# Will this change to a Trainium2 kernel pass its check?

The kernel runs 3 model parts in a row (granite350, mixerl, yuan) on the 8 cores of one Trainium2 chip. It is written with Tile and Bass and kept as a source tree under src/, which a build step joins into one file. The check builds it, runs it in the instruction-level simulator with the race detector on, and compares the outputs with a reference. The source before the change passes.

## The change

~~~diff
--- a/src/common/arena.py
+++ b/src/common/arena.py
@@ -2,7 +2,7 @@
 from src.common.isa import BANK, BF, F32, P
 CONSTS = {
     "ident": ((128,), BF), "mask": ((128,), BF), "mask_t": ((2, 128), BF), "ones": ((128,), F32), "neg": ((128,), F32),
-    "onesb": ((128,), BF), "negb": ((128,), BF), "half": ((8,), F32), "rows": ((128,), BF), "cols": ((45,), F32), "colb": ((16,), BF),
+    "half": ((8,), F32), "onesb": ((128,), BF), "negb": ((128,), BF), "rows": ((128,), BF), "cols": ((45,), F32), "colb": ((16,), BF),
 }
 GRANITE_W = {"g_wo": ((8, 128), BF), "g_wgu": ((8, 512), BF), "g_wd": ((2, 1024), BF)}
 MIXER_W = {"m_wtu": ((3, 512), BF), "m_wtd": ((4, 384), BF), "m_wup": ((8, 512), BF), "m_wdn": ((4, 1024), BF), "m_row": ((3, 128), BF), "m_vec": ((3, 128), BF)}
@@ -12,8 +12,8 @@
     "g_y": ((8, 128), BF), "m_y": ((3, 128), BF), "g_part": ((3, 1024), BF), "g_parts": ((3, 8, 128), BF),
 }
 GRANITE_FRONT = {
-    "g_x": ((8, 1024), BF), "g_wqkv": ((8, 256), BF), "g_gain": ((8,), BF), "g_ga": ((8,), F32), "g_cs": ((8, 2, 32), BF), "g_rstd": ((8,), F32), "g_junk": ((1024,), BF), "g_xt": ((2, 8, 128), BF), "g_ss": ((8,), F32), "g_csr": ((2, 2, 32), F32), "g_t1": ((3, 2, 32), F32), "g_t2": ((3, 2, 32), F32),
-    "g_qk": ((2, 192), BF), "g_q": ((8, 2, 128), BF), "g_k": ((1024,), BF), "g_v": ((8, 66), BF), "g_nmx": ((2, 2), F32),
+    "g_x": ((8, 1024), BF), "g_wqkv": ((8, 256), BF), "g_gain": ((8,), BF), "g_ga": ((8,), F32), "g_cs": ((8, 2, 32), BF), "g_rstd": ((8,), F32), "g_xt": ((3, 8, 128), BF), "g_ss": ((8,), F32), "g_csr": ((3, 2, 32), F32), "g_t1": ((3, 2, 32), F32), "g_t2": ((3, 2, 32), F32),
+    "g_qk": ((3, 192), BF), "g_q": ((8, 2, 128), BF), "g_k": ((1024,), BF), "g_v": ((8, 66), BF), "g_nmx": ((2, 2), F32),
     "g_nm": ((2,), BF), "g_p": ((8, 2, 128), BF), "g_rs": ((2,), F32), "g_mixn": ((128,), BF),
 }
 GRANITE_FFN = {
@@ -21,6 +21,7 @@
     "g_junk1": ((8, 128), BF), "g_x1": ((8, 65), F32), "g_x1g": ((3, 8, 65), F32), "g_hr": ((8,), F32), "g_cc": ((8,), F32),
     "g_th": ((256,), F32), "g_tmp": ((256,), F32), "g_hid": ((256,), BF), "g_hidt": ((2, 128), BF),
 }
+JUNK = {"y_w": YUAN_W["y_w"], "g_junk": ((1024,), BF)}
 MIXER = {
     "m_h2g": ((8, 210), F32), "m_h": ((3, 128), F32), "m_hb": ((3, 128), BF), "m_u": ((4, 128), BF), "m_mv": ((3, 2), F32), "m_rs": ((3,), F32), "m_sh": ((3,), F32),
     "m_x2": ((3, 128), F32), "m_xb": ((3, 128), BF), "m_h2t": ((210,), F32), "m_hid": ((4, 384), BF), "m_srow": ((512,), BF), "m_bcol": ((4,), F32),
@@ -37,11 +38,11 @@
 YUAN_OUT = {"y_y": ((2, 2, 128), BF), "y_yall0": ((2, 8, 128), BF), "y_yall1": ((2, 8, 128), BF)}
 LAYOUT = [
     ("consts", CONSTS, None), ("granite_w", GRANITE_W, None), ("mixer_w", MIXER_W, None), ("yuan_w", YUAN_W, None), ("kept", KEPT, None),
-    ("front", GRANITE_FRONT, None), ("ffn", GRANITE_FFN, None), ("mixer", MIXER, "front"), ("mixer_part", MIXER_PART, "front"), ("mixer_pre", MIXER_PRE, "front"), ("yuan", {**MIXER, **YUAN}, "front"), ("yuan_out", YUAN_OUT, "ffn"),
+    ("junk", JUNK, "yuan_w"), ("front", GRANITE_FRONT, None), ("ffn", GRANITE_FFN, None), ("mixer", MIXER, "front"), ("mixer_part", MIXER_PART, "front"), ("mixer_pre", MIXER_PRE, "front"), ("yuan", {**MIXER, **YUAN}, "front"), ("yuan_out", YUAN_OUT, "ffn"),
     ("yuan_parts", YUAN_PARTS, "mixer_w"),
 ]
 SIZE = {BF: 2, F32: 4}
-FRONT, PEAKS, WEIGHTS, MIXED, GATE = (0, 1), 2, (3, 4), 5, (6, 7)
+FRONT, PEAKS, WEIGHTS, MIXED, GATE = (0, 1, 6), 2, (3, 4), 5, (6, 7)
 TOKENS, HIDDEN, MIXED_UP = (0, 1), (0, 1, 2, 3), (4, 5)
 def bytes_of(shape, dtype):
     n = SIZE[dtype]
--- a/src/common/consts.py
+++ b/src/common/consts.py
@@ -3,14 +3,14 @@
 def emit(k, at, left):
     nc, t = k.nc, k.t
     pe, act, dve, pool = at
+    nc.vector.memset(t.half[:], -0.5).then_inc(k.dve, 1)
     nc.vector.memset(t.ones[:], 1.0).then_inc(k.dve, 1)
     nc.vector.memset(t.neg[:], FAR).then_inc(k.dve, 1)
-    nc.vector.wait_ge(k.dve, dve + 1)
+    nc.vector.wait_ge(k.dve, dve + 2)
     nc.vector.tensor_copy(t.onesb[:], t.ones[:]).then_inc(k.dve, 1)
-    nc.vector.wait_ge(k.dve, dve + 2)
+    nc.vector.wait_ge(k.dve, dve + 3)
     nc.vector.tensor_copy(t.negb[:], t.neg[:]).then_inc(k.dve, 1)
-    nc.vector.memset(t.half[:], -0.5).then_inc(k.dve, 1)
-    nc.gpsimd.wait_ge(k.dve, dve + 3)
+    nc.gpsimd.wait_ge(k.dve, dve + 4)
     nc.gpsimd.affine_select(out=t.ident[:], in_=t.onesb[:], pattern=[[-1, 128]], compare_op=A.is_equal, fill=0.0, base=0, channel_multiplier=1).then_inc(k.pool, 1)
     nc.gpsimd.wait_ge(k.dve, dve + 5)
     nc.gpsimd.affine_select(out=t.mask[:], in_=t.negb[:], pattern=[[1, 128]], compare_op=A.is_gt, fill=0.0, base=0, channel_multiplier=-1).then_inc(k.pool, 1)
--- a/src/common/rms.py
+++ b/src/common/rms.py
@@ -1,17 +1,17 @@
 from src.common.isa import A, X
 def inverse_root(k, at, x, out, eps):
-    nc = k.nc
+    g = k.nc.gpsimd
     pe, act, dve, pool = at
-    nc.vector.tensor_scalar(out=out, in0=x, scalar1=eps, scalar2=None, op0=A.add).then_inc(k.dve, 1)
-    nc.gpsimd.wait_ge(k.dve, dve + 1)
-    nc.gpsimd.tensor_tensor(out=out, in0=out, in1=k.t.half[:, 0 : out.shape[1]], op=A.pow).then_inc(k.pool, 1)
-    return pe, act, dve + 1, pool + 1
+    g.tensor_scalar(out=out, in0=x, scalar1=eps, scalar2=None, op0=A.add).then_inc(k.pool, 1)
+    g.wait_ge(k.pool, pool + 1)
+    g.tensor_tensor(out=out, in0=out, in1=k.t.half[:, 0 : out.shape[1]], op=A.pow).then_inc(k.pool, 1)
+    return pe, act, dve, pool + 2
 def scale(k, at, sums, out, eps, landed):
     nc = k.nc
     pe, act, dve, pool = at
     nc.vector.wait_ge(*landed)
     nc.vector.tensor_reduce(out=out, in_=sums, axis=X, op=A.add).then_inc(k.dve, 1)
-    nc.vector.wait_ge(k.dve, dve + 1)
+    nc.gpsimd.wait_ge(k.dve, dve + 1)
     return inverse_root(k, (pe, act, dve + 1, pool), out, out, eps)
 def gate_scales(k, at, sums, half_r, scale_u, eps, landed):
     pe, act, dve, pool = scale(k, at, sums, half_r, 4 * eps, landed)
--- a/src/granite350/front.py
+++ b/src/granite350/front.py
@@ -1,16 +1,17 @@
 from src.common import pe as group
 from src.common.arena import FRONT
-from src.common.isa import A, BF, P
-def turn(k, t, at, left):
-    nc, m = k.nc, k.t
+from src.common.isa import A, BF, F, P
+SLOT = (0, 1, 2, 0, 1, 0, 1, 0)
+def turn(k, t, on_act, at, left):
+    nc, m, s = k.nc, k.t, SLOT[t]
     pe, act, dve, pool = at
-    bank = FRONT[t % 2]
-    b, to = k.banks[bank][:].bitcast(BF), m.g_xt[:, t % 2].rearrange("p c n -> p (c n)")
+    bank = FRONT[s]
+    b, to = k.banks[bank][:].bitcast(BF), m.g_xt[:, s].rearrange("p c n -> p (c n)")
     nc.tensor.wait_ge(*left["ident"])
     nc.tensor.wait_ge(*left["bank", bank])
     nc.tensor.wait_ge(k.load[f"x{t}"], 16)
     group.turn(nc, b, [m.g_x[:, t, c::8] for c in range(8)], m.ident).then_inc(k.pe, 1)
-    if t % 2 == 0:
+    if not on_act:
         nc.vector.wait_ge(k.pe, pe + 1)
         nc.vector.tensor_copy(to, b).then_inc(k.dve, 1)
         left["x turned", t] = left["bank", bank] = (k.dve, dve + 1)
@@ -20,42 +21,46 @@
     left["x turned", t] = left["bank", bank] = (k.act, act + 1)
     return pe + 1, act + 1, dve, pool
 def project(k, t, at, left):
-    nc, m = k.nc, k.t
+    nc, m, s = k.nc, k.t, SLOT[t]
     pe, act, dve, pool = at
-    bank = FRONT[t % 2]
-    qkv = k.banks[bank][:, 0:256]
+    qkv = k.banks[FRONT[s]][:, 0:256]
     rstd = m.g_rstd[:, t : t + 1]
     nc.tensor.wait_ge(*left["x turned", t])
     for folded in left["w_qkv"]:
         nc.tensor.wait_ge(*folded)
-    group.product(nc, qkv, [(m.g_xt[:, t % 2, c], m.g_wqkv[:, c]) for c in range(8)]).then_inc(k.pe, 1)
+    group.product(nc, qkv, [(m.g_xt[:, s, c], m.g_wqkv[:, c]) for c in range(8)]).then_inc(k.pe, 1)
     nc.gpsimd.wait_ge(*left["rstd", t])
     nc.gpsimd.wait_ge(k.load["cs0" if t < 3 else "cs1"], 32)
-    nc.gpsimd.tensor_scalar(out=m.g_csr[:, t % 2], in0=m.g_cs[:, t], scalar1=rstd, scalar2=None, op0=A.mult).then_inc(k.pool, 1)
+    nc.gpsimd.tensor_scalar(out=m.g_csr[:, s], in0=m.g_cs[:, t], scalar1=rstd, scalar2=None, op0=A.mult).then_inc(k.pool, 1)
     nc.vector.wait_ge(k.pool, pool + 1)
     nc.vector.wait_ge(k.pe, pe + 1)
-    nc.vector.tensor_scalar(out=m.g_v[:, t, 0:64], in0=qkv[:, 192:256], scalar1=rstd, scalar2=None, op0=A.mult).then_inc(k.dve, 1)
     z = qkv[:, 0:192].rearrange("p (h s n) -> p h s n", h=3, s=2)
-    cos = m.g_csr[:, t % 2, 0:1].unsqueeze(1).broadcast_to([P, 3, 2, 32])
+    cos = m.g_csr[:, s, 0:1].unsqueeze(1).broadcast_to([P, 3, 2, 32])
     nc.vector.wait_ge(*left["rotation"])
     nc.vector.tensor_tensor(out=m.g_t1[:], in0=z, in1=cos, op=A.mult).then_inc(k.dve, 1)
-    sin = m.g_csr[:, t % 2, 1:2].broadcast_to([P, 3, 32])
-    for s in range(2):
-        nc.vector.scalar_tensor_tensor(out=m.g_t2[:, :, s], in0=z[:, :, 1 - s], scalar=2.0 * s - 1.0, in1=sin, op0=A.mult, op1=A.mult).then_inc(k.dve, 1)
-    nc.vector.wait_ge(k.dve, dve + 4)
-    nc.vector.tensor_tensor(out=m.g_qk[:, t % 2].rearrange("p (h s n) -> p h s n", h=3, s=2), in0=m.g_t1[:], in1=m.g_t2[:], op=A.add).then_inc(k.dve, 1)
-    left["v", t], left["rotated", t] = (k.dve, dve + 1), (k.dve, dve + 5)
-    left["rotation"] = left["rotated", t]
-    return pe + 1, act, dve + 5, pool + 1
+    sin = m.g_csr[:, s, 1:2].broadcast_to([P, 3, 32])
+    for half in range(2):
+        nc.vector.scalar_tensor_tensor(out=m.g_t2[:, :, half], in0=z[:, :, 1 - half], scalar=2.0 * half - 1.0, in1=sin, op0=A.mult, op1=A.mult).then_inc(k.dve, 1)
+    nc.vector.wait_ge(k.dve, dve + 3)
+    nc.vector.tensor_tensor(out=m.g_qk[:, s].rearrange("p (h s n) -> p h s n", h=3, s=2), in0=m.g_t1[:], in1=m.g_t2[:], op=A.add).then_inc(k.dve, 1)
+    left["bank read", t] = (k.dve, dve + 3)
+    left["rotated", t] = left["rotation"] = (k.dve, dve + 4)
+    return pe + 1, act, dve + 4, pool + 1
 def split(k, t, at, left):
-    nc, m = k.nc, k.t
+    nc, m, s = k.nc, k.t, SLOT[t]
     pe, act, dve, pool = at
-    bank = k.banks[FRONT[t % 2]][:].bitcast(BF)
+    b = k.banks[FRONT[s]]
+    bank = b[:].bitcast(BF)
+    nc.scalar.wait_ge(*left["rstd", t])
+    nc.scalar.wait_ge(*left["bank read", t])
+    nc.scalar.activation(out=m.g_v[:, t, 0:64], in_=b[:, 192:256], func=F.Copy, scale=m.g_rstd[:, t : t + 1]).then_inc(k.act, 1)
     nc.tensor.wait_ge(*left["rotated", t])
-    group.turn(nc, bank, [m.g_qk[:, t % 2, h * 64 : h * 64 + 64] for h in range(3)], m.ident).then_inc(k.pe, 1)
+    nc.tensor.wait_ge(k.act, act + 1)
+    group.turn(nc, bank, [m.g_qk[:, s, h * 64 : h * 64 + 64] for h in range(3)], m.ident).then_inc(k.pe, 1)
     nc.scalar.wait_ge(k.pe, pe + 1)
     nc.scalar.copy(m.g_q[0:64, t].rearrange("p h n -> p (h n)"), bank[0:64, 0:256]).then_inc(k.act, 1)
     nc.scalar.copy(m.g_k[0:64, t * P : t * P + P], bank[0:64, 256:384]).then_inc(k.act, 1)
-    left["qk", t] = left["bank", FRONT[t % 2]] = (k.act, act + 2)
-    return pe + 1, act + 2, dve, pool
+    left["v", t] = (k.act, act + 1)
+    left["qk", t] = left["bank", FRONT[s]] = (k.act, act + 3)
+    return pe + 1, act + 3, dve, pool
 
--- a/src/granite350/scales.py
+++ b/src/granite350/scales.py
@@ -10,7 +10,7 @@
     left["squares", t] = left["junk"] = (k.act, act + 1)
     return pe, act + 1, dve, pool
 def scales(k, t, at, left):
-    k.nc.vector.wait_ge(*left["squares", t])
+    k.nc.gpsimd.wait_ge(*left["squares", t])
     at = rms.inverse_root(k, at, k.t.g_ss[:, t : t + 1], k.t.g_rstd[:, t : t + 1], EPS)
     left["rstd", t] = (k.pool, at[3])
     return at
--- a/src/mixerl/channels.py
+++ b/src/mixerl/channels.py
@@ -36,15 +36,16 @@
     nc.vector.wait_ge(k.h2_in, exchange.PIECE)
     for i in range(TILES):
         nc.vector.bn_aggr(out=m.m_mv[:, i], in_=m.m_h2g[:, :, 192 + 6 * i : 198 + 6 * i]).then_inc(k.dve, 1)
+    nc.gpsimd.wait_ge(k.dve, dve + 3)
+    rms.inverse_root(k, at, m.m_mv[:, :, 1], m.m_rs[:], EPS)
     nc.vector.wait_ge(k.dve, dve + 3)
-    rms.inverse_root(k, (pe, act, dve + 3, pool), m.m_mv[:, :, 1], m.m_rs[:], EPS)
     nc.vector.tensor_tensor(out=m.m_nm[:], in0=m.m_sh[:], in1=m.m_mv[:, :, 0], op=A.subtract).then_inc(k.dve, 1)
-    nc.vector.wait_ge(k.pool, pool + 1)
+    nc.vector.wait_ge(k.pool, pool + 2)
     nc.vector.tensor_copy(m.m_rh[:, 0], m.m_rs[:]).then_inc(k.dve, 1)
-    nc.vector.wait_ge(k.dve, dve + 6)
+    nc.vector.wait_ge(k.dve, dve + 5)
     nc.vector.tensor_tensor(out=m.m_rh[:, 1], in0=m.m_rs[:], in1=m.m_rh[:, 0], op=A.subtract).then_inc(k.dve, 1)
-    left["m deviations"] = (k.dve, dve + 7)
-    return pe, act, dve + 7, pool + 1
+    left["m deviations"] = (k.dve, dve + 6)
+    return pe, act, dve + 6, pool + 2
 def rows(k, at, left):
     nc, m = k.nc, k.t
     pe, act, dve, pool = at
--- a/src/mixerl/norm.py
+++ b/src/mixerl/norm.py
@@ -15,13 +15,14 @@
     mean, var = m.m_mv[:, i, 0:1], m.m_mv[:, i, 1:2]
     nc.vector.wait_ge(k.stat_in[i], exchange.PIECE)
     nc.vector.bn_aggr(out=m.m_mv[:, i], in_=m.m_bg[:, i]).then_inc(k.dve, 1)
+    nc.gpsimd.wait_ge(k.dve, dve + 1)
+    rms.inverse_root(k, at, var, m.m_rs[:, i : i + 1], EPS)
     nc.vector.wait_ge(k.dve, dve + 1)
-    rms.inverse_root(k, (pe, act, dve + 1, pool), var, m.m_rs[:, i : i + 1], EPS)
     nc.vector.wait_ge(*left["m_vec"])
     nc.vector.scalar_tensor_tensor(out=m.m_h[:, i], in0=m.g_y[:, i], scalar=mean, in1=m.m_vec[:, 0], op0=A.subtract, op1=A.mult).then_inc(k.dve, 1)
     nc.vector.tensor_tensor(out=m.m_sh[:, i : i + 1], in0=mean, in1=columns.col(k, "b_td", i), op=A.add).then_inc(k.dve, 1)
-    left["centered", i], left["shift", i], left["deviation", i] = (k.dve, dve + 3), (k.dve, dve + 4), (k.pool, pool + 1)
-    return pe, act, dve + 4, pool + 1
+    left["centered", i], left["shift", i], left["deviation", i] = (k.dve, dve + 2), (k.dve, dve + 3), (k.pool, pool + 2)
+    return pe, act, dve + 3, pool + 2
 def scale(k, i, at, left):
     nc, m = k.nc, k.t
     nc.vector.wait_ge(*left["deviation", i])
--- a/src/order.py
+++ b/src/order.py
@@ -1,13 +1,13 @@
 ORDER = [
-    ("consts",), ("squares", 0), ("scales", 0), ("prepare",), ("turn", 0), ("squares", 1), ("turn", 1), ("project", 0), ("scales", 1), ("squares", 2),
-    ("split", 0), ("squares", 3), ("project", 1), ("turn", 2), ("split", 1), ("others",), ("scales", 2), ("peak", 0, 0), ("row", 0), ("turn", 3),
+    ("consts",), ("squares", 0), ("scales", 0), ("prepare",), ("turn", 0, 0), ("squares", 1), ("turn", 1, 1), ("project", 0), ("scales", 1), ("squares", 2),
+    ("split", 0), ("squares", 3), ("project", 1), ("turn", 2, 0), ("split", 1), ("others",), ("scales", 2), ("peak", 0, 0), ("row", 0), ("turn", 3, 1),
     ("peak", 1, 0), ("project", 2), ("row", 1), ("scales", 3), ("weights", 0), ("norm", 0), ("split", 2), ("squares", 4), ("project", 3),
-    ("scales", 4), ("mix", 0), ("peak", 2, 0), ("turn", 4), ("weights", 1), ("send", 0), ("squares", 5), ("norm", 1), ("peak", 2, 1), ("mix", 1),
-    ("split", 3), ("send", 1), ("scales", 5), ("row", 2), ("project", 4), ("weights", 2), ("turn", 5), ("norm", 2), ("peak", 3, 0), ("mix", 2),
-    ("split", 4), ("resid", 0), ("peak", 3, 1), ("project", 5), ("row", 3), ("clear", 0), ("send", 2), ("rturn", 0), ("resid", 1), ("turn", 6),
+    ("scales", 4), ("mix", 0), ("peak", 2, 0), ("turn", 4, 0), ("weights", 1), ("send", 0), ("squares", 5), ("norm", 1), ("peak", 2, 1), ("mix", 1),
+    ("split", 3), ("send", 1), ("scales", 5), ("row", 2), ("project", 4), ("weights", 2), ("turn", 5, 1), ("norm", 2), ("peak", 3, 0), ("mix", 2),
+    ("split", 4), ("resid", 0), ("peak", 3, 1), ("project", 5), ("row", 3), ("clear", 0), ("send", 2), ("rturn", 0), ("resid", 1), ("turn", 6, 0),
     ("peak", 4, 0), ("weights", 3), ("squares", 6), ("peak", 4, 1), ("split", 5), ("rturn", 1), ("peak", 4, 2), ("resid", 2), ("peak", 4, 3),
     ("squares", 7), ("scales", 6), ("norm", 3), ("project", 6), ("rturn", 2), ("row", 4), ("mix", 3), ("gate", 0), ("peak", 5, 0), ("weights", 4),
-    ("send", 3), ("hturn", 0), ("scales", 7), ("peak", 5, 1), ("norm", 4), ("turn", 7), ("down", 0), ("peak", 5, 2), ("split", 6), ("mix", 4),
+    ("send", 3), ("hturn", 0), ("scales", 7), ("peak", 5, 1), ("norm", 4), ("turn", 7, 1), ("down", 0), ("peak", 5, 2), ("split", 6), ("mix", 4),
     ("gate", 1), ("peak", 5, 3), ("project", 7), ("hturn", 1), ("row", 5), ("gate", 2), ("peak", 6, 0), ("split", 7), ("down", 1), ("peak", 6, 1),
     ("send", 4), ("hturn", 2), ("peak", 6, 2), ("clear", 1), ("diag", 0), ("fold", 0, 0, (6, 7)), ("fold", 0, 1, (6, 7)), ("down", 2), ("peak", 6, 3),
     ("weights", 5), ("norm", 5), ("clear", 2), ("clear", 3), ("add", 0), ("mstat", 0), ("diag", 1), ("fold", 1, 0, (6, 7)), ("fold", 1, 1, (6, 7)),
~~~

## Review

The change moves arena regions, gives FRONT a third bank 6, moves inverse_root to the gpsimd engine and moves the value scaling to the scalar engine. Where do the layout bases put "yuan_w" and the new "junk" region, and who else holds bank 6?

~~~text
$ cat -n src/common/arena.py | sed -n '1,80p'
1	from types import SimpleNamespace
2	from src.common.isa import BANK, BF, F32, P
3	CONSTS = {
4	    "ident": ((128,), BF), "mask": ((128,), BF), "mask_t": ((2, 128), BF), "ones": ((128,), F32), "neg": ((128,), F32),
5	    "onesb": ((128,), BF), "negb": ((128,), BF), "half": ((8,), F32), "rows": ((128,), BF), "cols": ((45,), F32), "colb": ((16,), BF),
6	}
7	GRANITE_W = {"g_wo": ((8, 128), BF), "g_wgu": ((8, 512), BF), "g_wd": ((2, 1024), BF)}
8	MIXER_W = {"m_wtu": ((3, 512), BF), "m_wtd": ((4, 384), BF), "m_wup": ((8, 512), BF), "m_wdn": ((4, 1024), BF), "m_row": ((3, 128), BF), "m_vec": ((3, 128), BF)}
9	YUAN_W = {"y_w": ((8, 1376), BF), "y_wd": ((6, 2048), BF), "y_stage": ((4, 1376), BF), "y_dg": ((2, 2, 128), BF)}
10	KEPT = {
11	    "m_bs": ((3, 6), F32), "m_bg": ((3, 8, 6), F32), "g_yall0": ((3, 1024), BF), "g_yall1": ((2, 1024), BF), "g_yall2": ((3, 1024), BF), "m_yall": ((3, 1024), BF),
12	    "g_y": ((8, 128), BF), "m_y": ((3, 128), BF), "g_part": ((3, 1024), BF), "g_parts": ((3, 8, 128), BF),
13	}
14	GRANITE_FRONT = {
15	    "g_x": ((8, 1024), BF), "g_wqkv": ((8, 256), BF), "g_gain": ((8,), BF), "g_ga": ((8,), F32), "g_cs": ((8, 2, 32), BF), "g_rstd": ((8,), F32), "g_junk": ((1024,), BF), "g_xt": ((2, 8, 128), BF), "g_ss": ((8,), F32), "g_csr": ((2, 2, 32), F32), "g_t1": ((3, 2, 32), F32), "g_t2": ((3, 2, 32), F32),
16	    "g_qk": ((2, 192), BF), "g_q": ((8, 2, 128), BF), "g_k": ((1024,), BF), "g_v": ((8, 66), BF), "g_nmx": ((2, 2), F32),
17	    "g_nm": ((2,), BF), "g_p": ((8, 2, 128), BF), "g_rs": ((2,), F32), "g_mixn": ((128,), BF),
18	}
19	GRANITE_FFN = {
20	    "g_xs": ((8, 128), BF), "g_mix": ((8, 128), BF), "g_mixg": ((3, 8, 128), BF), "g_x1n": ((8, 128), F32), "g_x1b": ((2, 128), BF),
21	    "g_junk1": ((8, 128), BF), "g_x1": ((8, 65), F32), "g_x1g": ((3, 8, 65), F32), "g_hr": ((8,), F32), "g_cc": ((8,), F32),
22	    "g_th": ((256,), F32), "g_tmp": ((256,), F32), "g_hid": ((256,), BF), "g_hidt": ((2, 128), BF),
23	}
24	MIXER = {
25	    "m_h2g": ((8, 210), F32), "m_h": ((3, 128), F32), "m_hb": ((3, 128), BF), "m_u": ((4, 128), BF), "m_mv": ((3, 2), F32), "m_rs": ((3,), F32), "m_sh": ((3,), F32),
26	    "m_x2": ((3, 128), F32), "m_xb": ((3, 128), BF), "m_h2t": ((210,), F32), "m_hid": ((4, 384), BF), "m_srow": ((512,), BF), "m_bcol": ((4,), F32),
27	    "m_rh": ((2, 3), BF), "m_nm": ((3,), BF), "m_nrow": ((384,), BF), "m_rows": ((384,), F32), "m_junk": ((2, 128), BF), "y_t": ((130,), F32), "y_g": ((8, 130), F32),
28	    "m_parts": ((3, 8, 128), BF),
29	}
30	MIXER_PART = {"m_part": ((3, 1024), BF)}
31	MIXER_PRE = {"m_h2g": MIXER["m_h2g"], "m_pre": ((2, 384), F32)}
32	YUAN = {
33	    "y_hr": ((2,), F32), "y_r": ((2,), F32), "y_rh": ((2, 2), BF), "y_rows": ((256,), F32), "y_gh": ((3, 256), F32), "y_th": ((3, 256), F32),
34	    "y_hid": ((6, 256), BF),
35	}
36	YUAN_PARTS = {"y_part": ((4, 1024), BF), "y_parts": ((4, 8, 128), BF)}
37	YUAN_OUT = {"y_y": ((2, 2, 128), BF), "y_yall0": ((2, 8, 128), BF), "y_yall1": ((2, 8, 128), BF)}
38	LAYOUT = [
39	    ("consts", CONSTS, None), ("granite_w", GRANITE_W, None), ("mixer_w", MIXER_W, None), ("yuan_w", YUAN_W, None), ("kept", KEPT, None),
40	    ("front", GRANITE_FRONT, None), ("ffn", GRANITE_FFN, None), ("mixer", MIXER, "front"), ("mixer_part", MIXER_PART, "front"), ("mixer_pre", MIXER_PRE, "front"), ("yuan", {**MIXER, **YUAN}, "front"), ("yuan_out", YUAN_OUT, "ffn"),
41	    ("yuan_parts", YUAN_PARTS, "mixer_w"),
42	]
43	SIZE = {BF: 2, F32: 4}
44	FRONT, PEAKS, WEIGHTS, MIXED, GATE = (0, 1), 2, (3, 4), 5, (6, 7)
45	TOKENS, HIDDEN, MIXED_UP = (0, 1), (0, 1, 2, 3), (4, 5)
46	def bytes_of(shape, dtype):
47	    n = SIZE[dtype]
48	    for d in shape:
49	        n *= d
50	    return (n + 31) // 32 * 32
51	def offsets():
52	    base, end, out = {}, 0, {}
53	    for region, tensors, on in LAYOUT:
54	        at = base[region] = end if on is None else base[on]
55	        for name, (shape, dtype) in tensors.items():
56	            out[name] = at
57	            at += bytes_of(shape, dtype)
58	        end = max(end, at)
59	    return out, end
60	def slab_of(nc):
61	    return nc.sbuf_tensor("slab", [P, offsets()[1] // 4], F32)
62	def open_slab(nc):
63	    table, size = offsets()
64	    start = nc.sbuf_base - size
65	    assert start % 32 == 0
66	    return SimpleNamespace(
67	        **{name: nc.alloc_sbuf_tensor_at(name, [P, *shape], dtype, offset=start + table[name])
68	           for name, (shape, dtype) in {name: x for _, tensors, _ in LAYOUT for name, x in tensors.items()}.items()})
69	def open_banks(nc):
70	    return [nc.alloc_psum_tensor(f"bank{i}", [P, BANK], F32) for i in range(8)]
~~~

The arena lines give g_junk the first 2048 bytes of y_wd, just behind y_w, and make FRONT share bank 6 with GATE, held by none of PEAKS, WEIGHTS or MIXED. How does schedule.py thread left, the counters and the order of steps?

~~~text
$ cat -n src/schedule.py | sed -n '1,75p'
1	from src import order, outputs
2	from src.common import consts, stream
3	from src.granite350 import attend, ffn, finish as granite_finish, front, output, plan as granite_plan, prepare, scales
4	from src.mixerl import channels, finish as mixer_finish, norm, plan as mixer_plan, prepare as mixer_prepare, tokens
5	from src.yuan import down, fold, gate, plan as yuan_plan
6	STEPS = {
7	    "consts": consts.emit, "clear": consts.clear, "home": outputs.send, "show": outputs.show,
8	    "prepare": prepare.fold, "others": prepare.others, "squares": scales.squares, "scales": scales.scales,
9	    "turn": front.turn, "project": front.project, "split": front.split,
10	    "peak": attend.peak, "row": attend.row, "weights": attend.weights, "norm": attend.norm, "mix": attend.mix,
11	    "send": output.send_mix, "resid": output.residual, "rturn": output.turn,
12	    "gate": ffn.gate, "hturn": ffn.turn, "down": ffn.down, "add": granite_finish.add,
13	    "mvec": mixer_prepare.spread, "mstat": norm.stats, "mcenter": norm.center, "mscale": norm.scale, "mup": tokens.up, "mdn": tokens.down,
14	    "mout": tokens.hand_out, "mprep": channels.prepare, "mdev": channels.deviations, "mrow": channels.rows, "mcup": channels.up, "mcor": channels.correct,
15	    "mbias": channels.add_bias, "mcdn": channels.down,
16	    "madd": mixer_finish.add, "mhand": mixer_finish.hand_over,
17	    "diag": fold.diagonals, "fold": fold.fold, "yscale": gate.scales, "yrow": gate.rows, "ygate": gate.gate, "yact": gate.activate, "yhid": gate.hidden,
18	    "ydn": down.down, "yadd": down.add,
19	}
20	def run(k):
21	    for load in granite_plan.loads(k):
22	        stream.issue(k, load)
23	    stream.trickle(k, mixer_plan.loads(k) + yuan_plan.loads(k), 500)
24	    left = {("bank", b): (k.pe, 0) for b in range(8)}
25	    left["junk"], left["rotation"] = (k.act, 0), (k.dve, 0)
26	    at = (0, 0, 0, 0)
27	    for what, *args in order.ORDER:
28	        at = STEPS[what](k, *args, at, left)
~~~

The complete order of steps fixes the sequence on each engine for the front, the gate and the later stages.

~~~text
$ cat -n src/order.py | sed -n '1,60p'
1	ORDER = [
2	    ("consts",), ("squares", 0), ("scales", 0), ("prepare",), ("turn", 0), ("squares", 1), ("turn", 1), ("project", 0), ("scales", 1), ("squares", 2),
3	    ("split", 0), ("squares", 3), ("project", 1), ("turn", 2), ("split", 1), ("others",), ("scales", 2), ("peak", 0, 0), ("row", 0), ("turn", 3),
4	    ("peak", 1, 0), ("project", 2), ("row", 1), ("scales", 3), ("weights", 0), ("norm", 0), ("split", 2), ("squares", 4), ("project", 3),
5	    ("scales", 4), ("mix", 0), ("peak", 2, 0), ("turn", 4), ("weights", 1), ("send", 0), ("squares", 5), ("norm", 1), ("peak", 2, 1), ("mix", 1),
6	    ("split", 3), ("send", 1), ("scales", 5), ("row", 2), ("project", 4), ("weights", 2), ("turn", 5), ("norm", 2), ("peak", 3, 0), ("mix", 2),
7	    ("split", 4), ("resid", 0), ("peak", 3, 1), ("project", 5), ("row", 3), ("clear", 0), ("send", 2), ("rturn", 0), ("resid", 1), ("turn", 6),
8	    ("peak", 4, 0), ("weights", 3), ("squares", 6), ("peak", 4, 1), ("split", 5), ("rturn", 1), ("peak", 4, 2), ("resid", 2), ("peak", 4, 3),
9	    ("squares", 7), ("scales", 6), ("norm", 3), ("project", 6), ("rturn", 2), ("row", 4), ("mix", 3), ("gate", 0), ("peak", 5, 0), ("weights", 4),
10	    ("send", 3), ("hturn", 0), ("scales", 7), ("peak", 5, 1), ("norm", 4), ("turn", 7), ("down", 0), ("peak", 5, 2), ("split", 6), ("mix", 4),
11	    ("gate", 1), ("peak", 5, 3), ("project", 7), ("hturn", 1), ("row", 5), ("gate", 2), ("peak", 6, 0), ("split", 7), ("down", 1), ("peak", 6, 1),
12	    ("send", 4), ("hturn", 2), ("peak", 6, 2), ("clear", 1), ("diag", 0), ("fold", 0, 0, (6, 7)), ("fold", 0, 1, (6, 7)), ("down", 2), ("peak", 6, 3),
13	    ("weights", 5), ("norm", 5), ("clear", 2), ("clear", 3), ("add", 0), ("mstat", 0), ("diag", 1), ("fold", 1, 0, (6, 7)), ("fold", 1, 1, (6, 7)),
14	    ("row", 6), ("resid", 3), ("peak", 7, 0), ("rturn", 3), ("add", 1), ("mstat", 1), ("peak", 7, 1), ("resid", 4), ("mix", 5), ("peak", 7, 2),
15	    ("add", 2), ("mstat", 2), ("peak", 7, 3), ("diag", 2), ("fold", 2, 0, (6, 7)), ("fold", 2, 1, (6, 7)), ("rturn", 4), ("row", 7), ("mvec",),
16	    ("gate", 3), ("send", 5), ("weights", 6), ("mcenter", 0), ("mscale", 0), ("mcenter", 1), ("mscale", 1), ("mcenter", 2), ("mscale", 2),
17	    ("norm", 6), ("diag", 3), ("fold", 3, 0, (6, 7)), ("fold", 3, 1, (6, 7)), ("hturn", 3), ("mup", 0), ("mup", 1), ("mup", 2), ("down", 3),
18	    ("mix", 6), ("mdn",), ("mout",), ("resid", 5), ("gate", 4), ("send", 6), ("diag", 4), ("fold", 4, 0, (6, 7)), ("fold", 4, 1, (6, 7)),
19	    ("rturn", 5), ("weights", 7), ("hturn", 4), ("diag", 5), ("fold", 5, 0, (6, 7)), ("fold", 5, 1, (6, 7)), ("norm", 7), ("down", 4), ("add", 3),
20	    ("mix", 7), ("gate", 5), ("resid", 6), ("diag", 6), ("fold", 6, 0, (6, 7)), ("fold", 6, 1, (6, 7)), ("rturn", 6), ("hturn", 5), ("diag", 7),
21	    ("fold", 7, 0, (6, 7)), ("fold", 7, 1, (6, 7)), ("send", 7), ("add", 4), ("mprep",), ("mdev",), ("mcup", 0), ("mcup", 1), ("mrow",), ("mcor", 0),
22	    ("mcup", 2), ("mcor", 1), ("mcup", 3), ("mcor", 2), ("mcor", 3), ("mcdn", 0), ("mcdn", 1), ("resid", 7), ("mcdn", 2), ("mbias",), ("madd", 0),
23	    ("rturn", 7), ("gate", 6), ("madd", 1), ("mhand", 0), ("mhand", 1), ("home", 0), ("down", 5), ("hturn", 6), ("madd", 2), ("down", 6), ("gate", 7),
24	    ("hturn", 7), ("down", 7), ("home", 1), ("yscale",), ("ygate", 0), ("yrow",), ("yact", 0), ("ygate", 1), ("yact", 1), ("yhid", 0), ("ygate", 2),
25	    ("yact", 2), ("yhid", 1), ("ygate", 3), ("yact", 3), ("yhid", 2), ("ygate", 4), ("yact", 4), ("yhid", 3), ("ygate", 5), ("yact", 5), ("yhid", 4),
26	    ("yhid", 5), ("ydn", 0, 0), ("add", 5), ("ydn", 0, 1), ("add", 6), ("ydn", 1, 0), ("add", 7), ("home", 2), ("show", 0), ("show", 1), ("show", 2),
27	    ("yadd", 0, 0), ("yadd", 0, 1), ("ydn", 1, 1), ("yadd", 1, 0), ("show", 3), ("yadd", 1, 1), ("show", 4),
28	]
~~~

The order puts squares 5 before split 3 and project 5 after; SLOT gives tiles 3 and 5 g_csr[0]. Hazards: (a) gpsimd g_csr rewrite lost its DVE wait in inverse_root; (b) g_junk against y_wd loads; (c) bank 6 sharing; (d) g_v readers. Which waits does attend.py carry?

~~~text
$ cat -n src/granite350/attend.py | sed -n '1,80p'
1	from src.common import pe as group
2	from src.common.arena import MIXED, PEAKS, WEIGHTS
3	from src.common.isa import A, BF, F, P, X
4	from src.granite350.config import SCALE
5	def jobs(t):
6	    n = (t + 1) * P
7	    return [(0, 2, 0, n)] if t < 2 else [(h, h + 1, a, min(a + 512, n)) for h in range(2) for a in range(0, n, 512)]
8	def peak(k, t, j, at, left):
9	    nc, m = k.nc, k.t
10	    pe, act, dve, pool = at
11	    bank = k.banks[PEAKS]
12	    h0, h1, a, b = jobs(t)[j]
13	    w = b - a
14	    if t == 0:
15	        nc.tensor.wait_ge(*left["masks"])
16	        nc.tensor.wait_ge(*left["operands"])
17	    nc.tensor.wait_ge(*left["qk", t])
18	    nc.tensor.wait_ge(*left["bank", PEAKS])
19	    for h in range(h0, h1):
20	        s = bank[:, (h - h0) * w : (h - h0) * w + w]
21	        mm = nc.tensor.matmul(s, lhsT=m.g_q[:, t, h], rhs=m.g_k[:, a:b], start=True, stop=b <= t * P)
22	        if b > t * P:
23	            mm = nc.tensor.matmul(s[:, w - P : w], lhsT=m.ident[:], rhs=m.mask[:], start=False, stop=True)
24	    mm.then_inc(k.pe, 1)
25	    to = m.g_nm[:, h0:h1] if t < 4 else m.g_nmx[:, h0, a // 512 : a // 512 + 1]
26	    nc.vector.wait_ge(k.pe, pe + 1)
27	    nc.vector.tensor_reduce(out=to, in_=bank[:, 0 : (h1 - h0) * w].rearrange("p (h n) -> p h n", n=w), axis=X, op=A.max, negate=True).then_inc(k.dve, 1)
28	    dve += 1
29	    if t >= 4 and j == 3:
30	        nc.vector.wait_ge(k.dve, dve)
31	        nc.vector.tensor_tensor(out=m.g_nm[:], in0=m.g_nmx[:, :, 0], in1=m.g_nmx[:, :, 1], op=A.min).then_inc(k.dve, 1)
32	        dve += 1
33	    left["bank", PEAKS] = (k.dve, dve)
34	    return pe + 1, act, dve, pool
35	def row(k, t, at, left):
36	    nc, m = k.nc, k.t
37	    pe, act, dve, pool = at
38	    bank = k.banks[PEAKS]
39	    nc.tensor.wait_ge(*left["bank", PEAKS])
40	    for h in range(2):
41	        mm = nc.tensor.matmul(bank[64:65, h * P : h * P + P], lhsT=m.g_nm[:, h : h + 1], rhs=m.ident[:], start=True, stop=True)
42	    mm.then_inc(k.pe, 1)
43	    nc.scalar.wait_ge(k.pe, pe + 1)
44	    nc.scalar.copy(m.g_q[64:65, t].rearrange("p h n -> p (h n)"), bank[64:65, 0:256]).then_inc(k.act, 1)
45	    left["row", t] = left["bank", PEAKS] = (k.act, act + 1)
46	    return pe + 1, act + 1, dve, pool
47	def weights(k, t, at, left):
48	    nc, m = k.nc, k.t
49	    pe, act, dve, pool = at
50	    pv = k.banks[MIXED]
51	    pairs = (t + 2) // 2
52	    nc.tensor.wait_ge(*left["bank", WEIGHTS[0]])
53	    nc.tensor.wait_ge(*left["row", t])
54	    for p in range(pairs + 1):
55	        if p < pairs:
56	            keys = range(2 * p, min(2 * p + 2, t + 1))
57	            s = k.banks[WEIGHTS[p % 2]]
58	            nc.tensor.wait_ge(*left["bank", WEIGHTS[p % 2]])
59	            for j in keys:
60	                c = (j % 2) * 256
61	                mm = nc.tensor.matmul(s[:, c : c + 256], lhsT=m.g_k[:, j * P : j * P + P], rhs=m.g_q[:, t].rearrange("p h n -> p (h n)"), start=True, stop=j < t)
62	                if j == t:
63	                    mm = nc.tensor.matmul(s[:, c : c + 256], lhsT=m.ident[:], rhs=m.mask_t[:].rearrange("p h n -> p (h n)"), start=False, stop=True)
64	            mm.then_inc(k.pe, 1)
65	            nc.scalar.wait_ge(k.pe, pe + 1 + p)
66	            nc.scalar.activation(out=m.g_p[:, keys[0] : keys[-1] + 1].rearrange("p j h n -> p (j h n)"), in_=s[:, 0 : len(keys) * 256], func=F.Exp, scale=SCALE).then_inc(k.act, 1)
67	            left["bank", WEIGHTS[p % 2]] = (k.act, act + 1 + p)
68	        if p > 0:
69	            if p == 1:
70	                nc.tensor.wait_ge(*left["v", t])
71	                nc.tensor.wait_ge(*left["bank", MIXED])
72	            nc.tensor.wait_ge(k.act, act + p)
73	            for j in range(2 * p - 2, min(2 * p, t + 1)):
74	                for h in range(2):
75	                    mm = nc.tensor.matmul(pv[:, h * 128 : h * 128 + 65], lhsT=m.g_p[:, j, h], rhs=m.g_v[:, j, 0:65], start=j + h == 0, stop=(j, h) == (t, 1))
76	    mm.then_inc(k.pe, 1)
77	    left["mixed", t] = (k.pe, pe + pairs + 1)
78	    return pe + pairs + 1, act + pairs, dve, pool
79	def norm(k, t, at, left):
80	    nc, m = k.nc, k.t
~~~

weights waits on left of "v" from the tensor engine. Hazard (a) needs the gpsimd program between project 3 and project 5, since a gpsimd wait there could stand behind DVE work of project 3. This grep lists the gpsimd lines of src/granite350: which instructions and waits does that engine have, and in which steps?

~~~text
$ grep -rnE 'gpsimd|k\.pool' src/granite350
src/granite350/output.py:7:    nc.gpsimd.wait_ge(*left["mix", t])
src/granite350/output.py:9:        nc.gpsimd.wait_ge(k.mix_ok[s], exchange.CREDIT * (t // SLOTS))
src/granite350/output.py:42:    nc.gpsimd.wait_ge(k.act, act + 1)
src/granite350/output.py:44:        nc.gpsimd.wait_ge(k.x1_ok[s], exchange.CREDIT * (t // SLOTS))
src/granite350/output.py:47:        nc.gpsimd.wait_ge(*left["mix read", t])
src/granite350/front.py:32:    nc.gpsimd.wait_ge(*left["rstd", t])
src/granite350/front.py:33:    nc.gpsimd.wait_ge(k.load["cs0" if t < 3 else "cs1"], 32)
src/granite350/front.py:34:    nc.gpsimd.tensor_scalar(out=m.g_csr[:, t % 2], in0=m.g_cs[:, t], scalar1=rstd, scalar2=None, op0=A.mult).then_inc(k.pool, 1)
src/granite350/front.py:35:    nc.vector.wait_ge(k.pool, pool + 1)
src/granite350/ffn.py:46:        nc.gpsimd.wait_ge(*left["x1 read", t])
src/granite350/scales.py:15:    left["rstd", t] = (k.pool, at[3])
~~~

Hazard (b) needs the loads and readers of y_wd. This grep asks where src names y_wd, y_w and g_junk outside arena.py, and thus which load writes the bytes that g_junk now takes.

~~~text
$ grep -rnE '\by_wd|\by_w\b|g_junk\b|y_stage' src
src/common/arena.py:9:YUAN_W = {"y_w": ((8, 1376), BF), "y_wd": ((6, 2048), BF), "y_stage": ((4, 1376), BF), "y_dg": ((2, 2, 128), BF)}
src/common/arena.py:15:    "g_x": ((8, 1024), BF), "g_wqkv": ((8, 256), BF), "g_gain": ((8,), BF), "g_ga": ((8,), F32), "g_cs": ((8, 2, 32), BF), "g_rstd": ((8,), F32), "g_junk": ((1024,), BF), "g_xt": ((2, 8, 128), BF), "g_ss": ((8,), F32), "g_csr": ((2, 2, 32), F32), "g_t1": ((3, 2, 32), F32), "g_t2": ((3, 2, 32), F3
src/granite350/scales.py:9:    nc.scalar.activation(out=m.g_junk[:], in_=m.g_x[:, t], func=F.Square, scale=2.0**-5, accum_out=m.g_ss[:, t : t + 1]).then_inc(k.act, 1)
src/yuan/down.py:16:            mm = nc.tensor.matmul(k.banks[b][:], lhsT=m.y_hid[0:n, j, i * P : i * P + P], rhs=m.y_wd[0:n, j, cols], start=j == 0, stop=j == len(BLOCKS) - 1)
src/yuan/gate.py:36:        group.product(nc, k.banks[b][0:n, 0:TOKENS], [(m.y_w[:, r, c : c + n], m.y_g[:, r, 0:P].bitcast(BF)) for r in range(8)]).then_inc(k.pe, 1)
src/yuan/plan.py:10:        for half, to, row in ((0, m.y_w[:, c], c * P), (1, m.y_stage[:, c % STAGES], 1024 + c * P)):
src/yuan/plan.py:16:        out += [("wd", None, m.y_wd[0:n, j, b : b + 512], k.ins["yuan_w_down"][a : a + n, b : b + 512]) for b in range(0, 2048, 512)]
src/yuan/fold.py:22:        b, w = k.banks[bank][:, 0:HALF], m.y_w[:, c, a : a + HALF]
src/yuan/fold.py:24:        group.product(nc, b, [(m.y_dg[:, c % 2, 0], w), (m.y_dg[:, c % 2, 1], m.y_stage[:, c % STAGES, a : a + HALF])]).then_inc(k.pe, 1)
~~~

Hazard (b) also depends on when the mixer and yuan loads are issued, which run hands to stream.trickle. This grep asks how stream.py issues and gates those loads, and which engine queue carries them.

~~~text
$ grep -rnE . src/common/stream.py
1:ON_ACT = ("g_a", "cs0")
2:def issue(k, load):
3:    name, ready, dst, src = load
4:    queue = k.nc.scalar if name in ON_ACT else k.nc.sync
5:    if ready:
6:        queue.wait_ge(*ready)
7:    queue.dma_start(out=dst, in_=src).then_inc(k.load[name], 16)
8:def trickle(k, loads, pause):
9:    for load in loads:
10:        issue(k, load)
11:        k.nc.sync.nop(cycle_cnt=pause)
~~~

stream.py sends the loads other than g_a and cs0 down the sync queue in list order, those with a ready behind a wait on it, and plan.py line 16 gives the y_wd loads no ready. Which loads stand ahead of y_wd in plan.py, and with which waits?

~~~text
$ cat -n src/yuan/plan.py | sed -n '1,40p'
1	from src.common.isa import P
2	from src.yuan.config import BLOCKS, HIDDEN, STAGES
3	ALL = ("core_a", "core_b", "hbm")
4	SPEC = {"yuan_w_gate": (None, ALL), "yuan_w_up": (None, ALL), "yuan_w_down": (ALL, None)}
5	SETS = {**{f"w{c}": 8 for c in range(8)}, "wd": 24}
6	def loads(k):
7	    m = k.t
8	    out = []
9	    for c in range(8):
10	        for half, to, row in ((0, m.y_w[:, c], c * P), (1, m.y_stage[:, c % STAGES], 1024 + c * P)):
11	            for i, n in enumerate(("yuan_w_gate", "yuan_w_up")):
12	                ready = (k.fold, 4 * (c - STAGES) + 2 * i + 2) if half and c >= STAGES else None
13	                for a in (0, HIDDEN // 2):
14	                    out.append((f"w{c}", ready, to[:, i * HIDDEN + a : i * HIDDEN + a + HIDDEN // 2], k.ins[n][row : row + P, a : a + HIDDEN // 2]))
15	    for j, (a, n) in enumerate(BLOCKS):
16	        out += [("wd", None, m.y_wd[0:n, j, b : b + 512], k.ins["yuan_w_down"][a : a + n, b : b + 512]) for b in range(0, 2048, 512)]
17	    return out
~~~

Whether y_wd can land before the last g_junk write depends on the semaphore on which the stage loads ahead of it wait. Which instruction in fold.py increments that semaphore, and which steps of ORDER does it belong to?

~~~text
$ cat -n src/yuan/fold.py | sed -n '1,50p'
1	from src.common import columns, pe as group
2	from src.common.isa import A
3	from src.yuan.config import HIDDEN, STAGES
4	HALF = HIDDEN // 2
5	def diagonals(k, c, at, left):
6	    nc, m = k.nc, k.t
7	    pe, act, dve, pool = at
8	    nc.gpsimd.wait_ge(*left["columns"])
9	    if c > 1:
10	        nc.gpsimd.wait_ge(k.fold, 4 * (c - 1))
11	    for q in range(2):
12	        nc.gpsimd.tensor_scalar(out=m.y_dg[:, c % 2, q], in0=m.ident[:], scalar1=columns.col(k, "y_g", 8 * q + c), scalar2=None, op0=A.mult).then_inc(k.pool, 1)
13	    left["diagonals", c] = (k.pool, pool + 2)
14	    return pe, act, dve, pool + 2
15	def fold(k, c, h, banks, at, left):
16	    nc, m = k.nc, k.t
17	    pe, act, dve, pool = at
18	    nc.tensor.wait_ge(k.load[f"w{c}"], 128)
19	    nc.tensor.wait_ge(*left["diagonals", c])
20	    for i, bank in enumerate(banks):
21	        a = h * HIDDEN + i * HALF
22	        b, w = k.banks[bank][:, 0:HALF], m.y_w[:, c, a : a + HALF]
23	        nc.tensor.wait_ge(*left["bank", bank])
24	        group.product(nc, b, [(m.y_dg[:, c % 2, 0], w), (m.y_dg[:, c % 2, 1], m.y_stage[:, c % STAGES, a : a + HALF])]).then_inc(k.pe, 1)
25	        nc.scalar.wait_ge(k.pe, pe + i + 1)
26	        nc.scalar.copy(w, b).then_inc(k.fold, 1)
27	        left["bank", bank] = (k.fold, 4 * c + 2 * h + i + 1)
28	    return pe + 2, act, dve, pool
~~~

For hazard (a), output.py has gpsimd waits on left of "mix" and on "mix read". What do send_mix and residual wait for?

~~~text
$ cat -n src/granite350/output.py | sed -n '1,60p'
1	from src.common import columns, exchange, pe as group
2	from src.common.arena import GATE
3	from src.common.isa import A, BF, F, P
4	from src.granite350.config import RESIDUAL, SLOTS, TILES
5	def send_mix(k, t, at, left):
6	    nc, m, s = k.nc, k.t, t % SLOTS
7	    nc.gpsimd.wait_ge(*left["mix", t])
8	    if t >= SLOTS:
9	        nc.gpsimd.wait_ge(k.mix_ok[s], exchange.CREDIT * (t // SLOTS))
10	    exchange.gather(k, m.g_mixg[:, s], m.g_mix[:, t], k.mix_in[s])
11	    return at
12	def residual(k, t, at, left):
13	    nc, m, s = k.nc, k.t, t % SLOTS
14	    pe, act, dve, pool = at
15	    b = k.banks[GATE[0]][:, 0:P]
16	    nc.tensor.wait_ge(*left["bank", GATE[0]])
17	    nc.tensor.wait_ge(k.load["w_o"], 16)
18	    nc.tensor.wait_ge(k.mix_in[s], exchange.PIECE * (t // SLOTS + 1))
19	    group.product(nc, b, [(m.g_mixg[:, s, r], m.g_wo[:, r]) for r in range(8)]).then_inc(k.pe, 1)
20	    nc.vector.wait_ge(k.load["xs"], 16)
21	    nc.vector.wait_ge(k.pe, pe + 1)
22	    nc.vector.scalar_tensor_tensor(out=m.g_x1n[:, t], in0=b, scalar=RESIDUAL, in1=m.g_xs[:, t], op0=A.mult, op1=A.add).then_inc(k.dve, 1)
23	    nc.vector.wait_ge(k.dve, dve + 1)
24	    nc.vector.tensor_copy(m.g_x1b[:, t % 2], m.g_x1n[:, t]).then_inc(k.dve, 1)
25	    nc.scalar.wait_ge(k.dve, dve + 1)
26	    stat = m.g_x1[:, t, 64:65]
27	    nc.scalar.activation(out=m.g_junk1[:, t], in_=m.g_x1n[:, t], func=F.Square, scale=2.0**-4, accum_out=stat).then_inc(k.act, 1)
28	    left["bank", GATE[0]] = (k.dve, dve + 1)
29	    left["x1", t], left["mix read", t] = (k.dve, dve + 2), (k.pe, pe + 1)
30	    return pe + 1, act + 1, dve + 2, pool
31	def turn(k, t, at, left):
32	    nc, m, s = k.nc, k.t, t % SLOTS
33	    pe, act, dve, pool = at
34	    b = k.banks[GATE[1]][:].bitcast(BF)[:, 0:P]
35	    nc.tensor.wait_ge(*left["bank", GATE[1]])
36	    nc.tensor.wait_ge(*left["x1", t])
37	    group.turn(nc, b, [m.g_x1b[:, t % 2]], m.ident).then_inc(k.pe, 1)
38	    nc.scalar.wait_ge(*left["columns"])
39	    nc.scalar.wait_ge(k.pe, pe + 1)
40	    nc.scalar.activation(out=m.g_x1[:, t, 0:64].bitcast(BF), in_=b, func=F.Copy, scale=columns.col(k, "g_m")).then_inc(k.act, 1)
41	    left["bank", GATE[1]] = (k.act, act + 1)
42	    nc.gpsimd.wait_ge(k.act, act + 1)
43	    if t >= SLOTS:
44	        nc.gpsimd.wait_ge(k.x1_ok[s], exchange.CREDIT * (t // SLOTS))
45	    exchange.gather(k, m.g_x1g[:, s], m.g_x1[:, t], k.x1_in[s])
46	    if t + SLOTS < TILES:
47	        nc.gpsimd.wait_ge(*left["mix read", t])
48	        exchange.credit(k, k.mix_ok[s])
49	    return pe + 1, act + 1, dve, pool
~~~

weights sets left of "mixed" on the tensor engine; norm and mix follow. Which engine waits on what in norm and mix, since send_mix on gpsimd waits on left of "mix" and may order g_csr[0] behind project 3?

~~~text
$ cat -n src/granite350/attend.py | sed -n '79,125p'
79	def norm(k, t, at, left):
80	    nc, m = k.nc, k.t
81	    pe, act, dve, pool = at
82	    both = k.banks[MIXED][:, 0:256].rearrange("p (h n) -> p h n", h=2)
83	    nc.vector.wait_ge(*left["mixed", t])
84	    nc.vector.reciprocal(m.g_rs[:], both[:, :, 64:65].rearrange("p h o -> p (h o)")).then_inc(k.dve, 1)
85	    nc.vector.wait_ge(k.dve, dve + 1)
86	    r = m.g_rs[:].unsqueeze(2).broadcast_to([P, 2, 64])
87	    nc.vector.tensor_tensor(out=m.g_mixn[:].rearrange("p (h n) -> p h n", h=2), in0=both[:, :, 0:64], in1=r, op=A.mult).then_inc(k.dve, 1)
88	    left["normed", t] = (k.dve, dve + 2)
89	    return pe, act, dve + 2, pool
90	def mix(k, t, at, left):
91	    nc, m = k.nc, k.t
92	    pe, act, dve, pool = at
93	    b = k.banks[MIXED][:].bitcast(BF)[:, 0:P]
94	    nc.tensor.wait_ge(*left["normed", t])
95	    group.turn(nc, b, [m.g_mixn[:]], m.ident).then_inc(k.pe, 1)
96	    nc.scalar.wait_ge(k.pe, pe + 1)
97	    nc.scalar.copy(m.g_mix[:, t], b).then_inc(k.act, 1)
98	    left["mix", t] = left["bank", MIXED] = (k.act, act + 1)
99	    return pe + 1, act + 1, dve, pool
~~~

y_wd stands behind the w7 stage waits on fold, whose increments are scalar copies after squares 7; send 1 waits on mix 1, behind norm 1 and project 3 on vector. Hazard (b) needs the value of STAGES and the complete list of those who increment, clear or wait on the semaphore fold. This grep asks where src names either one.

~~~text
$ grep -rnE 'k\.fold|STAGES|fold\b.*alloc|semaphore|sem_clear|BLOCKS =' src
src/common/kit.py:6:    k.pe, k.act, k.dve, k.pool = (nc.alloc_semaphore(n) for n in ("pe", "act", "dve", "pool"))
src/common/kit.py:7:    k.load = {name: nc.alloc_semaphore(f"load {name}") for name in sets}
src/common/kit.py:8:    k.sent, k.told, k.posted = (nc.alloc_semaphore(n) for n in ("sent", "told", "posted"))
src/common/kit.py:10:        setattr(k, name + "_in", [nc.alloc_semaphore(f"{name}_in{s}") for s in range(3)])
src/common/kit.py:11:        setattr(k, name + "_ok", [nc.alloc_semaphore(f"{name}_ok{s}") for s in range(3)])
src/common/kit.py:12:    k.parts_in = {n: [nc.alloc_semaphore(f"{n}_parts_in{s}") for s in range(slots)] for n, (slots, _) in parts.RINGS.items()}
src/common/kit.py:13:    k.parts_ok = [nc.alloc_semaphore(f"parts_ok{s}") for s in range(3)]
src/common/kit.py:14:    k.stat_in = [nc.alloc_semaphore(f"stat_in{n}") for n in range(4)]
src/common/kit.py:15:    k.y0_in, k.y2_in = ([nc.alloc_semaphore(f"{n}{i}") for i in range(c)] for n, c in (("y0_in", 3), ("y2_in", 2)))
src/common/kit.py:16:    k.y1_in, k.h2_in, k.yt_in = (nc.alloc_semaphore(n) for n in ("y1_in", "h2_in", "yt_in"))
src/common/kit.py:17:    k.fold = nc.alloc_semaphore("fold")
src/common/kit.py:18:    k.shown = {n: tc.alloc_semaphore(f"shown {n}", fresh=True) for n in ("g_yall0", "g_yall1", "g_yall2", "m_yall", "y_yall0", "y_yall1")}
src/common/kit.py:19:    k.end = tc.alloc_semaphore("end", fresh=True)
src/yuan/config.py:4:BLOCKS = [(j * 128, min(128, 688 - j * 128)) for j in range(6)]
src/yuan/config.py:5:STAGES = 4
src/yuan/gate.py:32:    nc.tensor.wait_ge(k.fold, 32)
src/yuan/plan.py:2:from src.yuan.config import BLOCKS, HIDDEN, STAGES
src/yuan/plan.py:10:        for half, to, row in ((0, m.y_w[:, c], c * P), (1, m.y_stage[:, c % STAGES], 1024 + c * P)):
src/yuan/plan.py:12:                ready = (k.fold, 4 * (c - STAGES) + 2 * i + 2) if half and c >= STAGES else None
src/yuan/fold.py:3:from src.yuan.config import HIDDEN, STAGES
src/yuan/fold.py:10:        nc.gpsimd.wait_ge(k.fold, 4 * (c - 1))
src/yuan/fold.py:24:        group.product(nc, b, [(m.y_dg[:, c % 2, 0], w), (m.y_dg[:, c % 2, 1], m.y_stage[:, c % STAGES, a : a + HALF])]).then_inc(k.pe, 1)
src/yuan/fold.py:26:        nc.scalar.copy(w, b).then_inc(k.fold, 1)
src/yuan/fold.py:27:        left["bank", bank] = (k.fold, 4 * c + 2 * h + i + 1)
~~~

No hazard named so far stayed open on the lines read. Does the changed kernel bear this out in the check?

## Verdict

1. The change moves inverse_root wholly to gpsimd, the g_v scaling to scalar, gives tile 2 bank 6 and third slots, and lays g_junk on y_wd.
2. g_csr weighs most: inverse_root's vector wait ordered its rewrite before. Tile 5 rewrites slot 0 of tile 3, and squares 5 precedes split 3. But gpsimd's send 1 waits for mix 1, hence for norm 1, which follows project 3 on vector. For tiles 3, 4, 6 and 7, squares follows the split of the slot's former tile, and split waits on "bank read".
3. g_junk and y_wd had separate bytes. Now the y_wd loads follow the w7 loads on the sync queue, the last two of which wait for fold 16. Fold 3's scalar copies follow squares 7 in ORDER.
4. Bank 6: turn 2 to split 2 precede resid 0, which waits on left["bank", 6].
5. g_v: scalar waits for "bank read" and "rstd"; the transposes wait for act + 1; weights wait on left["v", t].
6. The gpsimd adds of inverse_root wait for the scalar squares, the vector reduction or bn_aggr.
7. New waits point to earlier ORDER steps or to earlier lines of their own step, so a cycle is unlikely.

Forecast: passes.

## The check

~~~text
tile_stack_granite350_mixerl_yuan.py: 37 modules, 1195 lines
Relative error of output 0 in the simulator: 1.579e-03
Relative error of output 1 in the simulator: 3.446e-03
Relative error of output 2 in the simulator: 4.530e-03
1 passed
~~~

## What the pass rests on

The changed kernel passed, so the waits of split held, of which the scalar wait on left of "bank read" guards the new g_v read of PSUM. This grep asks what name the race detector reports.

~~~text
$ grep -rnE 'RaceCondition|race_detect|detect_race' lib/concourse
(library or docs, not printed)
~~~

The grep showed that race_detector.pyi names RaceCondition (line 41) and its subclass PsumBankConflict (line 44). The scalar wait on left of "bank read" is the wait to take away. Does the g_v copy then meet the tensor engine's product in the same bank?

The wait in split on left["bank read", t] holds scalar's g_v copy until vector has read the q and k columns, and vector waits for the tensor engine's product. Without it, the copy waits on "rstd" alone, which says nothing of the product into the same bank. Scalar should likely read columns 192 to 256 of bank 0 unordered with the product of project 0, so the race detector should report a data race, as RaceCondition or its subclass PsumBankConflict, between the tensor engine and scalar.

~~~diff
--- a/src/granite350/front.py
+++ b/src/granite350/front.py
@@ -52,7 +52,6 @@
     b = k.banks[FRONT[s]]
     bank = b[:].bitcast(BF)
     nc.scalar.wait_ge(*left["rstd", t])
-    nc.scalar.wait_ge(*left["bank read", t])
     nc.scalar.activation(out=m.g_v[:, t, 0:64], in_=b[:, 192:256], func=F.Copy, scale=m.g_rstd[:, t : t + 1]).then_inc(k.act, 1)
     nc.tensor.wait_ge(*left["rotated", t])
     nc.tensor.wait_ge(k.act, act + 1)
~~~

A data race: the race detector likely stops the run at tile 0, with a RaceCondition or PsumBankConflict on bank 0 between the scalar copy into g_v and the tensor engine's product.

~~~text
tile_stack_granite350_mixerl_yuan.py: 37 modules, 1194 lines
E   concourse.bass_interp.WorkerRaceCondition: Worker process crashed during simulation: 1 (exit code 1), 2 (exit code 1), 3 (exit code 1), 4 (exit code 1), 5 (exit code 1), 6 (exit code 1), 7 (exit code 1), 8 (exit code 1)
E   Worker 1 raised bass_rust.PsumBankConflict: PSUM bank conflict (core 0): Activation READ(bank0) and the earlier PE WRITE(bank0) both use PSUM bank 0, partitions 0-31, and nothing orders them: the earlier instruction is PE instruction #24 and engine Activation is only synchronized with PE instructions through #16. Two engines may not access one 2048-byte PSUM bank within the same 32-partition quadrant at the same time, reads included and whether or not their bytes overlap (here partitions 0-127 on PE and 0-127 on Activation): the bank is one single-ported RAM per partition and the hardware does not arbitrate. On trn2 the NEFF runs to completion and NRT reports TRAINIUM_NC_ERROR_TYPE_PSUM_COLLISION (NRT_EXEC_COMPLETED_WITH_ERR, code 1004), a colliding read can return corrupted data and a colliding Activation or DVE write is mostly dropped; measured for every pairing of a PE write, an Activation read or write and a DVE read or write in one block, clean across quadrants and across banks. Order the two with a semaphore wait, or put them on different banks. (neuron-cc's scheduler fence
E   Prior Instruction I-549 :  PE Matmult out=[dt.float32@bank0_set:[[512, 128], [1, 256]]] in=[dt.bfloat16@timed_kernel/g_wqkv_130_set+1792:[[2048, 128], [1, 256]], dt.bfloat16@timed_kernel/g_xt_135_set+896:[[3072, 128], [1, 128]]] start_tensor_calc=False stop_tensor_calc=True tile_size=(128, 128) tile_position=(0, 0)  update:S[pe]++1 layer=timed_kernel
E   Current Instruction I-569 : ACT Activation wait:S[pool]>=6 out=[dt.bfloat16@timed_kernel/g_v_143_set:[[528, 128], [1, 64]]] in=[dt.float32@bank0_set+192:[[512, 128], [1, 64]], 0, dt.float32@timed_kernel/g_rstd_134_set:[[8, 128], [1, 1]], 0] func=ActivationFunctionType.Copy  update:S[act]++1 layer=timed_kernel
E   Prior WRITE AP: PhysicalAccessPattern(ap=[[512, 128], [1, 256]], offset=0, dtype=dt.float32, dynamic_ap_info=None, memref='bank0', memsetref='bank0_set', shape_register=None, bass_ap=None)
E   Current READ AP: PhysicalAccessPattern(ap=[[512, 128], [1, 64]], offset=192, dtype=dt.float32, dynamic_ap_info=None, memref='bank0', memsetref='bank0_set', shape_register=None, bass_ap=None)
E   Prior Instruction Traceback:
E     File "test_sim_stack_granite350_mixerl_yuan.py", line 1161, in test_tile_stack_granite350_mixerl_yuan
E       _rtest()
E     File "test_sim_stack_granite350_mixerl_yuan.py", line 867, in test_tile_stack_granite350_mixerl_yuan
E       _ret = tile_stack_granite350_mixerl_yuan_kernel(tc, ins, outs)
E     File "src/main.py:16, in tile_stack_granite350_mixerl_yuan_kernel
E       schedule__run(k)
E     File "src/schedule.py:28, in schedule__run
E       at = schedule__STEPS[what](k, *args, at, left)
E     File "src/granite350/front.py:31, in granite350_front__project
E       common_pe__product(nc, qkv, [(m.g_xt[:, s, c], m.g_wqkv[:, c]) for c in range(8)]).then_inc(k.pe, 1)
E     File "src/common/pe.py:3, in common_pe__product
E       last = nc.tensor.matmul(out, lhsT=lhs, rhs=rhs, start=i == 0, stop=i == len(pairs) - 1)
E   Current Instruction Traceback:
E     File "test_sim_stack_granite350_mixerl_yuan.py", line 1161, in test_tile_stack_granite350_mixerl_yuan
E       _rtest()
E     File "test_sim_stack_granite350_mixerl_yuan.py", line 867, in test_tile_stack_granite350_mixerl_yuan
E       _ret = tile_stack_granite350_mixerl_yuan_kernel(tc, ins, outs)
E     File "src/main.py:16, in tile_stack_granite350_mixerl_yuan_kernel
E       schedule__run(k)
E     File "src/schedule.py:28, in schedule__run
E       at = schedule__STEPS[what](k, *args, at, left)
E     File "src/granite350/front.py:55, in granite350_front__split
E       nc.scalar.activation(out=m.g_v[:, t, 0:64], in_=b[:, 192:256], func=common_isa__F.Copy, scale=m.g_rstd[:, t : t + 1]).then_inc(k.act, 1)
E   (The other workers' errors are in this exception's `raised`, and on stderr.)
1 failed
~~~

## Why

In src/granite350/front.py the change moves the g_v copy from vector to scalar. In split, scalar waits on left["bank read", t], a count of the semaphore dve that vector reaches after its own wait for the product in project. The changed kernel passed with this wait. With it alone removed, the run failed with PsumBankConflict: the Activation read of bank 0 into g_v was unordered with the earlier PE write of the product, PE instruction 24, while Activation was synchronized with PE through instruction 16. The runs do not isolate the g_csr reuse, g_junk on the bytes of y_wd, or tile 2 in bank 6.

Across these runs, the g_v read of the product's bank held where the reading engine's waits led back to that product, and failed where they did not.

Read before the verdict: src/common/arena.py:1-80, src/schedule.py:1-75, src/order.py:1-60, src/granite350/attend.py:1-80, src/yuan/plan.py:1-40, src/yuan/fold.py:1-50, src/granite350/output.py:1-60, src/granite350/attend.py:79-125.
